# Will this change to a Trainium2 kernel pass its check?

The kernel runs 3 model parts in a row (vith, stable3, phimoe) on the 8 cores of one Trainium2 chip. It is written with Tile and Bass and kept as a source tree under src/, which a build step joins into one file. The check builds it, runs it in the instruction-level simulator with the race detector on, and compares the outputs with a reference. The source before the change passes.

## The change

~~~diff
--- a/src/common/attention.py
+++ b/src/common/attention.py
@@ -8,11 +8,10 @@
     heads: int
     scale: float
     causal: bool
-def prepare(k, qk, v, heads):
-    nc = k.nc
-    nc.gpsimd.memset(qk[64:128, :, :], 0.0)
-    nc.gpsimd.memset(qk[TOP : TOP + 1, heads:, :], 1.0)
-    nc.gpsimd.memset(v[:, :, :, E : E + 1], 1.0)
+def prepare(engine, qk, v, heads):
+    engine.memset(qk[64:128, :, :], 0.0)
+    engine.memset(qk[TOP : TOP + 1, heads:, :], 1.0)
+    engine.memset(v[:, :, :, E : E + 1], 1.0)
 def keys_of(c, tile):
     return (tile + 1) * 128 if c.causal else c.tokens
 def maxima(k, c, b, qk):
--- a/src/phimoe/plan.py
+++ b/src/phimoe/plan.py
@@ -2,7 +2,7 @@
 BUFS = [
     ("p.w_gate", c.CHUNKS * 2 * c.F * 2, "v.attn", "p.up", 1),
     ("p.w_up", c.CHUNKS * 2 * c.F * 2, "v.mlp0", "p.up", 1),
-    ("p.w_down", c.KD * c.D * 2, "s.two", "p.up", 1),
+    ("p.w_down", c.KD * c.D * 2, "p.up", "p.up", 1),
     ("p.cols16", 2 * c.CHUNKS * 2, "start", "v.qkv", 1),
     ("p.cols", 2 * c.CHUNKS * 4, "start", "p.up", 1),
     ("p.gates16", 4 * 2, "start", "p.up", 1),
--- a/src/phimoe/select.py
+++ b/src/phimoe/select.py
@@ -7,7 +7,7 @@
     mask, mask16 = k.sb("p.mask", [128, 2, c.EXPERTS], F32), k.sb("p.mask16", [128, 2, c.EXPERTS])
     nc.vector.tensor_scalar(mask[:].rearrange("p j x -> p (j x)"), flat, 0.0, None, op0=ALU.not_equal)
     nc.vector.tensor_copy(mask16[:], mask[:])
-    ps = k.ps("small", [128, 3, c.EXPERTS])
+    ps = k.ps("mid", [128, 3, c.EXPERTS])
     for j in range(2):
         nc.tensor.matmul(ps[:, j, :], lhsT=k.consts.upper[:], rhs=mask16[:, j, :], start=True, stop=j == 0)
         if j:
--- a/src/phimoe/sparse.py
+++ b/src/phimoe/sparse.py
@@ -6,28 +6,33 @@
 TILES += [(1, q, slice(0, 128), slice(128 * q - 448, 128 * q - 320)) for q in range(4, 7)]
 def scaled(k, out, ps, m):
     gain, bias = k["p.cols"][:, 0, m : m + 1], k["p.cols"][:, 1, m : m + 1]
-    if m % 3 == 2:
+    if m % 9 in (1, 3, 5, 7):
         k.nc.scalar.activation(out, ps, ACT.Identity, bias=bias, scale=gain)
     else:
         k.nc.vector.tensor_scalar(out, ps, gain, bias, op0=ALU.mult, op1=ALU.add)
-def picked(k):
+def picked(k, out):
     h, take = k["p.h"][:].rearrange("p j (q m) -> p j m q", m=c.CHUNKS), k["p.take"]
-    out = k.sb("p.picked", [128, c.CHUNKS, N])
     for q in range(0, c.CHUNKS, 4):
-        ps = k.ps("mid", [128, 4, N])
+        ps = k.ps("wide", [128, 4, N])
         for m in range(q, q + 4):
             for j in range(2):
                 k.nc.tensor.matmul(ps[:, m - q, :], lhsT=h[:, j, m, :], rhs=take[:, j, :], start=j == 0, stop=j == 1)
         for m in range(q, q + 4):
             scaled(k, out[:, m, :], ps[:, m - q, :], m)
-    return out
-def hidden(k, x):
+        yield range(q, q + 4)
+def hidden(k):
     nc = k.nc
+    x = k.sb("p.picked", [128, c.CHUNKS, N])
     both = [k.ps("mid", [128, c.KD, c.SLOTS]) for _ in range(2)]
-    for ps, w in zip(both, (k["p.w_gate"], k["p.w_up"])):
-        for e, q, part, cols in TILES:
-            for m in range(c.CHUNKS):
-                nc.tensor.matmul(ps[part, q, :], lhsT=w[:, e, m, cols], rhs=x[:, m, e * c.SLOTS : (e + 1) * c.SLOTS], start=m == 0, stop=m == c.CHUNKS - 1)
+    ahead = picked(k, x)
+    chunks = next(ahead)
+    while chunks is not None:
+        more = next(ahead, None)
+        for m in chunks:
+            for ps, w in zip(both, (k["p.w_gate"], k["p.w_up"])):
+                for i, (e, q, part, cols) in enumerate(TILES):
+                    nc.tensor.matmul(ps[part, q, :], lhsT=w[:, e, m, cols], rhs=x[:, m, e * c.SLOTS : (e + 1) * c.SLOTS], start=m == 0 and i == 0, stop=m == c.CHUNKS - 1, skip_group_check=True)
+        chunks = more
     silu, hid = k.sb("p.silu", [128, c.KD, c.SLOTS], F32), k.sb("p.hidden", [128, c.KD, c.SLOTS])
     nc.scalar.activation(silu[:], both[0][:], ACT.Silu)
     nc.vector.tensor_tensor(hid[:], both[1][:], silu[:], op=ALU.mult)
@@ -54,5 +59,5 @@
             nc.tensor.matmul(ps[:].rearrange("p s f -> p (s f)"), lhsT=give[:, j, :], rhs=rows[:, q * 512 : (q + 1) * 512], start=True, stop=True)
             (nc.scalar.copy if q % 2 else nc.vector.tensor_copy)(part[:, 2 * q : 2 * q + 2, j, :], ps[:])
 def run(k):
-    spread(k, down(k, hidden(k, picked(k))))
+    spread(k, down(k, hidden(k)))
 
--- a/src/schedule.py
+++ b/src/schedule.py
@@ -1,3 +1,4 @@
+from src.common.ctx import ACT
 from src.common.order import chain, run, take, weave
 from src.common.vectors import Vectors
 from src.phimoe import dense as p_dense
@@ -54,7 +55,7 @@
         if t < 6:
             v_qkv.project(k, t)
         if t:
-            v_qkv.add_bias(k, t - 1)
+            v_qkv.collect(k, t - 1)
         if t < 4:
             v_ln.normed(k, t + 2)
             v_ln.turned(k, t + 2)
@@ -62,6 +63,8 @@
             v_qkv.turn(k, t - 1)
         if t < 3:
             v_ln.statistics(k, t + 3)
+        if t == 3:
+            k.nc.scalar.preload_act_table(ACT.Exp)
     s_load.angles(k)
     p_load.vectors(k)
 def vith_attention(k):
@@ -71,6 +74,7 @@
     run(take(top, 2))
     k.vectors.turn()
     run(top)
+    v_fold.up(k)
     bias = s_fold.bias(k)
     weave(v_attn.weights(k, 1), v_attn.maxima(k, 2))
     run(take(bias, 1), v_attn.mix(k, 1))
@@ -78,10 +82,9 @@
     run(take(bias, 2), v_attn.mix(k, 2))
     v_ln.residual(k)
     weave(v_attn.weights(k, 0), take(bias, 6))
-    run(v_attn.mix(k, 0), p_select.prepare(k))
+    run(v_attn.mix(k, 0))
     return bias
 def vith_out(k, bias):
-    v_fold.up(k)
     run(v_out.project(k, 1))
     second = v_out.project(k, 2)
     run(take(second, 1))
@@ -89,8 +92,9 @@
     last = v_out.project(k, 0)
     run(take(last, 1))
     weave(last, v_out.normed(k, 2), take(bias, 5))
-    weave(v_out.normed(k, 0), (bias, 2), v_fold.up_gains(k))
+    weave(v_out.normed(k, 0), (bias, 2), (v_fold.up_gains(k), 2), p_select.prepare(k))
 def vith_mlp(k):
+    k.nc.scalar.preload_act_table(ACT.Gelu_apprx_tanh)
     s_fold.begin(k)
     fold = s_fold.chunks(k)
     weave((chain(v_mlp.up(k, 1), v_mlp.down(k, 1)), 2), take(fold, 5))
@@ -110,9 +114,10 @@
 def stable3_projections(k, up):
     s_qkv.begin(k)
     weave(s_qkv.run(k, 0), take(up, 5))
+    k.nc.scalar.preload_act_table(ACT.Exp)
     second = s_qkv.run(k, 1)
-    weave(s_attn.maxima(k, 0), take(second, 2), take(up, 3))
-    weave(s_attn.weights(k, 0), take(second, 2))
+    weave(s_attn.maxima(k, 0), take(second, 5), take(up, 3))
+    weave(s_attn.weights(k, 0), take(second, 3))
     run(s_attn.mix(k, 0), up)
     weave(second, v_finish.rows(k, 1), v_finish.rows(k, 2))
     run(v_finish.total(k, 0))
@@ -121,16 +126,14 @@
     k.sb("s.y", [128, 4, 320])
     for b in range(2):
         s_load.residual(k, b)
-    down = k.stream.pieces(*p_load.down(k))
-    weave(s_attn.maxima(k, 1), take(down, 5))
-    weave(s_attn.weights(k, 1), take(down, 5))
-    run(s_attn.mix(k, 1))
-    weave(s_out.run(k, 0), down)
+    run(s_attn.maxima(k, 1), s_attn.weights(k, 1), s_attn.mix(k, 1))
+    run(s_out.run(k, 0))
     p_norm.send(k)
     run(v_finish.rows(k, 0), s_out.run(k, 1))
-    v_finish.store(k)
     p_norm.run(k)
     p_norm.residual(k)
+    k.stream.load(*p_load.down(k))
+    v_finish.store(k)
     s_out.store(k)
 def phimoe(k):
     k.sb("p.part", [128, 8, 2, 256])
--- a/src/stable3/qkv.py
+++ b/src/stable3/qkv.py
@@ -3,7 +3,7 @@
 from src.stable3 import config as c
 from src.stable3 import ln
 def begin(k):
-    attention.prepare(k, k.sb("s.qk", [128, 2 * c.HEADS, c.TOKENS]), k.sb("s.val", [128, 4, c.HEADS, attention.V]), c.HEADS)
+    attention.prepare(k.nc.gpsimd, k.sb("s.qk", [128, 2 * c.HEADS, c.TOKENS]), k.sb("s.val", [128, 4, c.HEADS, attention.V]), c.HEADS)
 def turn(k, t, src, bias, rows):
     nc = k.nc
     cs, n = k["s.cs"], c.ROT
@@ -30,7 +30,8 @@
         for i in range(2):
             for m in range(c.CHUNKS):
                 k.pe = nc.tensor.matmul(ps[:, i, 0:480], lhsT=h[:, m, j * 128 : (j + 1) * 128], rhs=w[:, m, i, :], start=m == 0, stop=m == c.CHUNKS - 1)
-            yield
+                if m % 4 == 3:
+                    yield
         rows = k.sb("s.rows", [128, 2, c.HEADS, c.E])
         src = slots(ps[:])
         turn(k, t, src[:, :, 0 : c.HEADS], bias[:, :, 0 : c.HEADS], rows)
--- a/src/vith/fold.py
+++ b/src/vith/fold.py
@@ -8,11 +8,11 @@
         k.nc.vector.tensor_scalar_mul(folded[:, :, m, :], w[:, :, m, :], gain[:, m : m + 1])
 def biases(k):
     nc, w = k.nc, k["v.w_qkv"]
-    ps = k.ps("mid", [128, 3, c.WIDTH])
-    nc.tensor.matmul(ps[:], lhsT=k.consts.ones, rhs=k["v.b_row"][:], start=True, stop=False)
+    ps = k.ps("mid", [1, 3, c.WIDTH])
+    nc.tensor.matmul(ps[:], lhsT=k.consts.ones[:, 0:1], rhs=k["v.b_row"][:], start=True, stop=False)
     for m in range(c.CHUNKS):
-        nc.tensor.matmul(ps[:], lhsT=k["v.ga16"][:, 1, m : m + 1].to_broadcast([128, 128]), rhs=w[:, :, m, :], start=False, stop=m == c.CHUNKS - 1)
-    nc.scalar.copy(k.sb("v.bias", [128, 3, c.WIDTH], F32)[:], ps[:])
+        nc.tensor.matmul(ps[:], lhsT=k["v.ga16"][:, 1, m : m + 1], rhs=w[:, :, m, :], start=False, stop=m == c.CHUNKS - 1)
+    nc.scalar.copy(k.sb("v.bias", [1, 3, c.WIDTH])[:], ps[:])
 def up(k):
     nc, w = k.nc, k["v.w_up"]
     ps = k.ps("small", [128, c.HT])
--- a/src/vith/plan.py
+++ b/src/vith/plan.py
@@ -7,7 +7,7 @@
     ("v.w_down", c.HT * c.D * 2, "start", "v.mlp0", 1),
     ("v.w_fold", 3 * CH * c.WIDTH * 2, "start", "v.qkv", 1),
     ("v.b_row", 3 * c.WIDTH * 2, "start", "v.qkv", 1),
-    ("v.bias", 3 * c.WIDTH * 4, "start", "v.qkv", 1),
+    ("v.bias", 3 * c.WIDTH * 2, "start", "v.qkv", 1),
     ("v.ga16", 2 * CH * 2, "start", "v.qkv", 1),
     ("v.gain", CH * 4, "start", "v.qkv", 1),
     ("v.bup", c.HT * 4, "start", "v.mlp0", 1),
--- a/src/vith/qkv.py
+++ b/src/vith/qkv.py
@@ -3,14 +3,15 @@
 from src.vith import config as c
 def begin(k):
     rows = k.sb("v.rows", [128, 6, 3, c.HEADS, attention.V])
-    attention.prepare(k, k.sb("v.qk", [128, 2 * c.HEADS, c.TOKENS]), rows[:, :, 2], c.HEADS)
+    attention.prepare(k.nc.vector, k.sb("v.qk", [128, 2 * c.HEADS, c.TOKENS]), rows[:, :, 2], c.HEADS)
 def project(k, t):
     nc, w = k.nc, k["v.w_fold"]
     ps = k.t[f"v.ps{t}"] = k.ps("mid", [128, 3, c.HEADS, c.E])
     for m in range(c.CHUNKS):
-        nc.tensor.matmul(ps[:], lhsT=k[f"v.h1{t}"][:, m, :], rhs=w[:, :, m, :], start=m == 0, stop=m == c.CHUNKS - 1)
-def add_bias(k, t):
-    k.nc.vector.tensor_tensor(k["v.rows"][:, t, :, :, 0 : c.E], k[f"v.ps{t}"][:], k["v.bias"][:].rearrange("p s (h e) -> p s h e", e=c.E), op=ALU.add)
+        nc.tensor.matmul(ps[:], lhsT=k[f"v.h1{t}"][:, m, :], rhs=w[:, :, m, :], start=m == 0, stop=False)
+    nc.tensor.matmul(ps[:], lhsT=k.consts.ones, rhs=k["v.bias"][:], start=False, stop=True)
+def collect(k, t):
+    k.nc.scalar.copy(k["v.rows"][:, t, :, :, 0 : c.E], k[f"v.ps{t}"][:])
 def turn(k, t):
     tr = k.ps("mid", [128, 2, c.HEADS, 128], BF)
     for s in range(2):
~~~

## Review

The diff changes p.w_down's lifetime start in src/phimoe/plan.py, moves p_select.prepare and v_fold.up, and interleaves accumulation groups in hidden. Starting from src/schedule.py: where do the first phases begin, and what do they hold?

~~~text
$ cat -n src/schedule.py | sed -n '1,80p'
1	from src.common.order import chain, run, take, weave
2	from src.common.vectors import Vectors
3	from src.phimoe import dense as p_dense
4	from src.phimoe import finish as p_finish
5	from src.phimoe import load as p_load
6	from src.phimoe import norm_in as p_norm
7	from src.phimoe import select as p_select
8	from src.phimoe import sparse as p_sparse
9	from src.stable3 import attn as s_attn
10	from src.stable3 import fold as s_fold
11	from src.stable3 import ln as s_ln
12	from src.stable3 import load as s_load
13	from src.stable3 import out as s_out
14	from src.stable3 import qkv as s_qkv
15	from src.vith import attn as v_attn
16	from src.vith import config as vc
17	from src.vith import finish as v_finish
18	from src.vith import fold as v_fold
19	from src.vith import ln_in as v_ln
20	from src.vith import load as v_load
21	from src.vith import mlp as v_mlp
22	from src.vith import out as v_out
23	from src.vith import qkv as v_qkv
24	STAGES = ["start", "v.qkv", "v.attn", "v.out", "v.mlp", "v.mlp0", "s.one", "s.two", "p.up", "p.down", "end"]
25	def buffers(k):
26	    dram = lambda name, *shape: k.nc.dram_tensor(name, list(shape), k["dtype"])
27	    k.t["y0"] = [dram("y0", 3, 256, vc.D)] + [dram(f"y0_columns{b}", 256, 320) for b in (1, 2)]
28	    k.t["y1"] = dram("y1", 4, 128, 2560)
29	def vith_front(k):
30	    v_load.first_vectors(k)
31	    for t in range(2):
32	        v_load.tile(k, t)
33	    v_load.projections(k)
34	    for t in range(2, 6):
35	        v_load.tile(k, t)
36	    k.vectors = Vectors(k)
37	    v_qkv.begin(k)
38	    k.consts.rest(k)
39	    k.index("gpsimd")
40	    v_load.own_tokens(k)
41	    v_load.out_weights(k)
42	    s_load.weights(k)
43	    v_load.mlp_weights(k)
44	    v_ln.statistics(k, 0)
45	    v_ln.normed(k, 0)
46	    v_ln.turned(k, 0)
47	    v_ln.statistics(k, 1)
48	    v_fold.gains(k)
49	    v_ln.normed(k, 1)
50	    v_fold.biases(k)
51	    v_ln.turned(k, 1)
52	    v_ln.statistics(k, 2)
53	    for t in range(7):
54	        if t < 6:
55	            v_qkv.project(k, t)
56	        if t:
57	            v_qkv.add_bias(k, t - 1)
58	        if t < 4:
59	            v_ln.normed(k, t + 2)
60	            v_ln.turned(k, t + 2)
61	        if t:
62	            v_qkv.turn(k, t - 1)
63	        if t < 3:
64	            v_ln.statistics(k, t + 3)
65	    s_load.angles(k)
66	    p_load.vectors(k)
67	def vith_attention(k):
68	    s_load.out_weights(k)
69	    k.stream.load(*p_load.inner(k, "gate"))
70	    top = v_attn.maxima(k, 1)
71	    run(take(top, 2))
72	    k.vectors.turn()
73	    run(top)
74	    bias = s_fold.bias(k)
75	    weave(v_attn.weights(k, 1), v_attn.maxima(k, 2))
76	    run(take(bias, 1), v_attn.mix(k, 1))
77	    weave(v_attn.weights(k, 2), v_attn.maxima(k, 0))
78	    run(take(bias, 2), v_attn.mix(k, 2))
79	    v_ln.residual(k)
80	    weave(v_attn.weights(k, 0), take(bias, 6))
~~~

Lines 29-80 show vith_front building the folded bias before the projections, and vith_attention taking the bias fold beside the attention passes; the later phases lie further down. Reading on in src/schedule.py: where do the final stores fall, and what stands around the moved down load and p_select.prepare?

~~~text
$ cat -n src/schedule.py | sed -n '80,159p'
80	    weave(v_attn.weights(k, 0), take(bias, 6))
81	    run(v_attn.mix(k, 0), p_select.prepare(k))
82	    return bias
83	def vith_out(k, bias):
84	    v_fold.up(k)
85	    run(v_out.project(k, 1))
86	    second = v_out.project(k, 2)
87	    run(take(second, 1))
88	    weave(second, v_out.normed(k, 1))
89	    last = v_out.project(k, 0)
90	    run(take(last, 1))
91	    weave(last, v_out.normed(k, 2), take(bias, 5))
92	    weave(v_out.normed(k, 0), (bias, 2), v_fold.up_gains(k))
93	def vith_mlp(k):
94	    s_fold.begin(k)
95	    fold = s_fold.chunks(k)
96	    weave((chain(v_mlp.up(k, 1), v_mlp.down(k, 1)), 2), take(fold, 5))
97	    p_select.count(k)
98	    weave((v_mlp.up(k, 2), 2), take(fold, 2))
99	    down = v_mlp.down(k, 2)
100	    weave(take(down, 2), take(fold, 1))
101	    run(v_finish.total(k, 1))
102	    weave(down, s_ln.own(k, 0), take(fold, 2))
103	    up = k.stream.pieces(*p_load.inner(k, "up"))
104	    weave(v_mlp.up(k, 0), take(up, 3))
105	    down = v_mlp.down(k, 0)
106	    weave(take(down, 3), take(up, 2))
107	    run(v_finish.total(k, 2))
108	    weave(down, s_ln.own(k, 1), take(up, 1))
109	    return up
110	def stable3_projections(k, up):
111	    s_qkv.begin(k)
112	    weave(s_qkv.run(k, 0), take(up, 5))
113	    second = s_qkv.run(k, 1)
114	    weave(s_attn.maxima(k, 0), take(second, 2), take(up, 3))
115	    weave(s_attn.weights(k, 0), take(second, 2))
116	    run(s_attn.mix(k, 0), up)
117	    weave(second, v_finish.rows(k, 1), v_finish.rows(k, 2))
118	    run(v_finish.total(k, 0))
119	def stable3_output(k):
120	    k.sb("s.res", [128, 4, 320])
121	    k.sb("s.y", [128, 4, 320])
122	    for b in range(2):
123	        s_load.residual(k, b)
124	    down = k.stream.pieces(*p_load.down(k))
125	    weave(s_attn.maxima(k, 1), take(down, 5))
126	    weave(s_attn.weights(k, 1), take(down, 5))
127	    run(s_attn.mix(k, 1))
128	    weave(s_out.run(k, 0), down)
129	    p_norm.send(k)
130	    run(v_finish.rows(k, 0), s_out.run(k, 1))
131	    v_finish.store(k)
132	    p_norm.run(k)
133	    p_norm.residual(k)
134	    s_out.store(k)
135	def phimoe(k):
136	    k.sb("p.part", [128, 8, 2, 256])
137	    with k.tc.If(p_select.crowded(k)) as crowded:
138	        p_dense.run(k)
139	    with crowded.Else():
140	        p_sparse.run(k)
141	    p_finish.send(k)
142	    p_finish.total(k)
143	def run_all(k):
144	    buffers(k)
145	    vith_front(k)
146	    vith_out(k, vith_attention(k))
147	    up = vith_mlp(k)
148	    stable3_projections(k, up)
149	    stable3_output(k)
150	    phimoe(k)
~~~

The diff calls k.ps with the names small, mid and wide, and moves tiles between them. Following k.ps and k.sb from the diff: where are they defined, and which tile shapes do all callers of k.ps in src/ ask for?

~~~text
$ grep -rnE 'k\.ps\(|def ps|def sb|def __getitem__|preload_act_table|tile_pool|consts\.(ones|upper)' src
src/stable3/attn.py:12:    tr = k.ps("mid", [128, 5, 128], k["dtype"])
src/stable3/fold.py:21:    ps = k.ps("wide", [128, 2, 512])
src/stable3/qkv.py:29:        ps = k.ps("wide", [128, 2, 512])
src/stable3/qkv.py:40:        tr = k.ps("mid", [128, 2, c.HEADS, 128], k["dtype"])
src/stable3/out.py:13:        ps = k.ps("mid", [128, c.OWN])
src/common/norm.py:37:    ps = k.ps("small", [128, 2, n])
src/common/norm.py:38:    nc.tensor.matmul(ps[:], lhsT=k.consts.ones32[:], rhs=both[:], start=True, stop=True)
src/common/ctx.py:22:    def __getitem__(self, name):
src/common/ctx.py:27:    def sb(self, name, shape, dtype=BF):
src/common/ctx.py:30:    def ps(self, tag, shape, dtype=F32):
src/common/arena.py:37:        self.sb_cm = tc.tile_pool(name="arena", bufs=1)
src/common/arena.py:45:    def sb(self, name, shape, dtype=BF):
src/common/arena.py:52:    def ps(self, tag, shape, dtype):
src/common/vectors.py:16:        ps = k.ps("small", [128, N], BF)
src/common/attention.py:25:            s = k.ps("wide", [128, n])
src/common/attention.py:36:        row = k.ps("small", [128, 2, 2, 128])
src/common/attention.py:48:            s = k.ps("mid", [128, 2, 256])
src/common/attention.py:65:        av = k.ps("small", [128, 2, 2, 128])
src/vith/mlp.py:9:        ps = k.ps("mid", [128, 8, 32])
src/vith/mlp.py:19:        ps = k.ps("mid", [128, 2, 256])
src/vith/ln_in.py:5:    ps = k.ps("wide", [128, c.CHUNKS, 96], BF)
src/vith/ln_in.py:16:    ps = k.ps("wide", [128, c.CHUNKS, 128], BF)
src/vith/fold.py:11:    ps = k.ps("mid", [128, 3, c.WIDTH])
src/vith/fold.py:12:    nc.tensor.matmul(ps[:], lhsT=k.consts.ones, rhs=k["v.b_row"][:], start=True, stop=False)
src/vith/fold.py:18:    ps = k.ps("small", [128, c.HT])
src/vith/finish.py:7:    ps = k.ps("mid", [128, c.CHUNKS, 32])
src/vith/finish.py:16:    tr = k.ps("wide", [32, c.CHUNKS, 128], BF)
src/vith/qkv.py:9:    ps = k.t[f"v.ps{t}"] = k.ps("mid", [128, 3, c.HEADS, c.E])
src/vith/qkv.py:15:    tr = k.ps("mid", [128, 2, c.HEADS, 128], BF)
src/vith/out.py:8:    tr = k.ps("mid", [128, c.CHUNKS, 32], BF)
src/vith/out.py:15:    y = k.ps("mid", [128, c.CHUNKS, 32])
src/phimoe/sparse.py:17:        ps = k.ps("mid", [128, 4, N])
src/phimoe/sparse.py:26:    both = [k.ps("mid", [128, c.KD, c.SLOTS]) for _ in range(2)]
src/phimoe/sparse.py:39:        ps = k.ps("wide", [128, 2, 512])
src/phimoe/sparse.py:53:            ps = k.ps("mid", [128, 2, c.OWN])
src/phimoe/select.py:10:    ps = k.ps("small", [128, 3, c.EXPERTS])
src/phimoe/select.py:12:        nc.tensor.matmul(ps[:, j, :], lhsT=k.consts.upper[:], rhs=mask16[:, j, :], start=True, stop=j == 0)
src/phimoe/select.py:14:            nc.tensor.matmul(ps[:, j, :], lhsT=k.consts.ones_sq[:], rhs=mask16[:, 0, :], start=False, stop=True)
src/phimoe/select.py:16:        nc.tensor.matmul(ps[:, 2, :], lhsT=k.consts.ones_sq[:], rhs=mask16[:, j, :], start=j == 0, stop=j == 1)
src/phimoe/select.py:30:    tr = k.ps("mid", [128, 2, 128], BF)
(45 lines in all)
~~~

The k.ps lines show three tags, with small also used by the norm, fold, vectors and attention; lines 119-134 show p_norm.run before the new place of the down load. Hazards so far: PSUM slot lifetimes, placement of p.w_down, and reads without waits. Following src/common/arena.py:37-52 from that grep: how are slots and the stages of SBUF buffers placed?

~~~text
$ cat -n src/common/arena.py | sed -n '1,70p'
1	from concourse import mybir
2	from src.common.ctx import BF
3	CAPACITY = 212800
4	BANK = 2048
5	def fit(when, bufs, key):
6	    placed, out = [], {}
7	    for name, size, first, last, copies in sorted(bufs, key=lambda b: (key(b), b[0])):
8	        size = -(-size // 32) * 32 * copies
9	        a, b = when[first], when[last]
10	        assert a <= b, name
11	        at = 0
12	        for lo, hi in sorted((o, o + s) for o, s, x, y in placed if x <= b and a <= y):
13	            if at + size <= lo:
14	                break
15	            at = max(at, hi)
16	        placed.append((at, size, a, b))
17	        out[name] = at
18	    return out, max(o + s for o, s, _, _ in placed)
19	def solve(stages, bufs):
20	    when = {s: i for i, s in enumerate(stages)}
21	    span = lambda b: when[b[3]] - when[b[2]] + 1
22	    size = lambda b: b[1] * b[4]
23	    weigh = lambda seed: lambda b: -size(b) * span(b) ** 0.5 * (1.0 + (seed * 0.061 * (len(b[0]) * 7 + b[1] % 13) % 1.0) * (seed > 0))
24	    for key in (lambda b: -size(b), lambda b: (-span(b), -size(b)), lambda b: -span(b) * size(b), *(weigh(seed) for seed in range(60))):
25	        out, top = fit(when, bufs, key)
26	        if top <= CAPACITY:
27	            return out
28	    most = max((sum(-(-b[1] // 32) * 32 * b[4] for b in bufs if when[b[2]] <= i <= when[b[3]]), s) for s, i in when.items())
29	    raise ValueError(f"the plan needs {top} bytes of {CAPACITY}; the fullest stage holds {most}")
30	class Arena:
31	    def __init__(self, tc, stages, bufs, banks):
32	        names = [b[0] for b in bufs]
33	        assert len(set(names)) == len(names), "a buffer is planned twice"
34	        self.spec = {b[0]: b for b in bufs}
35	        self.offset = solve(stages, bufs)
36	        self.banks = banks
37	        self.sb_cm = tc.tile_pool(name="arena", bufs=1)
38	        self.ps_cm = tc.psum_pool(name="banks", bufs=1)
39	    def __enter__(self):
40	        self.sbuf, self.psum = self.sb_cm.__enter__(), self.ps_cm.__enter__()
41	        return self
42	    def __exit__(self, *exc):
43	        self.ps_cm.__exit__(*exc)
44	        self.sb_cm.__exit__(*exc)
45	    def sb(self, name, shape, dtype=BF):
46	        _, size, _, _, copies = self.spec[name]
47	        need = mybir.dt.size(dtype)
48	        for n in shape[1:]:
49	            need *= n
50	        assert need <= size, f"{name}: {need} bytes, planned {size}"
51	        return self.sbuf.tile(shape, dtype, name=name, tag=name, bufs=copies, offset=self.offset[name])
52	    def ps(self, tag, shape, dtype):
53	        first, copies, banks = self.banks[tag]
54	        pad = [shape[0], banks * BANK // mybir.dt.size(dtype)]
55	        return self.psum.tile(shape, dtype, name=tag, tag=tag, bufs=copies, offset=first * BANK, padded_shape=pad if len(shape) == 2 else None)
~~~

The grep listed src/phimoe/select.py:10, the count tile that the diff moves to mid. Reading the whole file: what does prepare hold, what does count read, in which shape and accumulation order are its matmuls, and who reads the result?

~~~text
$ cat -n src/phimoe/select.py | sed -n '1,60p'
1	from src.common.ctx import ALU, AX, BF, F32, I32
2	from src.phimoe import config as c
3	N = c.EXPERTS * c.SLOTS
4	def prepare(k):
5	    nc = k.nc
6	    gates, flat = k["p.gates"], k["p.gates"][:].rearrange("p j x -> p (j x)")
7	    mask, mask16 = k.sb("p.mask", [128, 2, c.EXPERTS], F32), k.sb("p.mask16", [128, 2, c.EXPERTS])
8	    nc.vector.tensor_scalar(mask[:].rearrange("p j x -> p (j x)"), flat, 0.0, None, op0=ALU.not_equal)
9	    nc.vector.tensor_copy(mask16[:], mask[:])
10	    ps = k.ps("small", [128, 3, c.EXPERTS])
11	    for j in range(2):
12	        nc.tensor.matmul(ps[:, j, :], lhsT=k.consts.upper[:], rhs=mask16[:, j, :], start=True, stop=j == 0)
13	        if j:
14	            nc.tensor.matmul(ps[:, j, :], lhsT=k.consts.ones_sq[:], rhs=mask16[:, 0, :], start=False, stop=True)
15	    for j in range(2):
16	        nc.tensor.matmul(ps[:, 2, :], lhsT=k.consts.ones_sq[:], rhs=mask16[:, j, :], start=j == 0, stop=j == 1)
17	    yield
18	    pos = k.sb("p.pos", [128, 3, c.EXPERTS], F32)
19	    nc.vector.tensor_copy(pos[:], ps[:])
20	    most = k.sb("p.most", [1, 1], F32)
21	    nc.vector.tensor_reduce(most[:], pos[0:1, 2, :], axis=AX.X, op=ALU.max)
22	    nc.vector.tensor_copy(k.sb("p.count", [1, 1], I32)[:], most[:])
23	    take, give = k.sb("p.take", [128, 2, N]), k.sb("p.give16", [128, 2, N])
24	    for j in range(2):
25	        for x in range(c.EXPERTS):
26	            at = slice(x * c.SLOTS, (x + 1) * c.SLOTS)
27	            for out, scale in ((take, mask), (give, gates)):
28	                nc.vector.tensor_scalar(out[:, j, at], k.consts.count[:, 0 : c.SLOTS], pos[:, j, x : x + 1], scale[:, j, x : x + 1], op0=ALU.is_equal, op1=ALU.mult)
29	    yield
30	    tr = k.ps("mid", [128, 2, 128], BF)
31	    for j in range(2):
32	        nc.tensor.transpose(tr[:, j, :], give[:, j, :], k.consts.eye[:])
33	    nc.vector.tensor_copy(k.sb("p.give", [128, 2, 128])[:], tr[:])
34	def count(k):
35	    k.t["p.tokens"] = k.nc.values_load(k["p.count"][0:1, 0:1], min_val=0, max_val=c.TOKENS)
36	def crowded(k):
37	    return k["p.tokens"] > c.SLOTS
~~~

The diff starts p.w_down at p.up instead of s.two and makes v.bias a bf16 row. Buffer lists and their lookups decide both: where are the lists and the banks set, and with which stages are the stable3 buffers listed?

~~~text
$ grep -rnE '^    \("[vsp]\.|BUFS|STAGES|\.ones|ones *=|^[A-Z_]+(, [A-Z_]+)* = ' src
src/main.py:10:ALL = ("core_a", "core_b", "hbm")
src/main.py:11:BANKS = {"wide": (0, 2, 2), "mid": (4, 3, 1), "small": (7, 1, 1)}
src/main.py:12:BUFS = consts.BUFS + vectors.BUFS + v_plan.BUFS + s_plan.BUFS + p_plan.BUFS
src/main.py:25:    with Arena(tc, schedule.STAGES, BUFS, BANKS) as k.arena:
src/stable3/config.py:2:TOKENS, D, HALF, E = 512, 2560, 1280, 80
src/stable3/config.py:3:BLOCKS = 2
src/stable3/config.py:4:HEADS = 4
src/stable3/config.py:5:WIDTH = HEADS * E
src/stable3/config.py:6:CHUNKS = HALF // 128
src/stable3/config.py:7:ROT = 10
src/stable3/config.py:8:OWN = D // 8
src/stable3/config.py:9:KO = D // 128
src/stable3/config.py:10:EPS = 1e-6
src/stable3/config.py:11:ATTN = Heads(name="s", tokens=TOKENS, heads=HEADS, scale=0.111803399, causal=True)
src/stable3/plan.py:2:CH = c.CHUNKS
src/stable3/plan.py:3:BUFS = [
src/stable3/plan.py:4:    ("s.w_qkv", 3 * 2 * CH * c.WIDTH * 2, "start", "v.mlp", 1),
src/stable3/plan.py:5:    ("s.w_o", c.KO * c.OWN * 2, "v.attn", "s.two", 1),
src/stable3/plan.py:6:    ("s.w_eff", CH * 2 * 480 * 2, "v.mlp", "s.one", 1),
src/stable3/plan.py:7:    ("s.bias", 2 * 480 * 4, "v.attn", "s.one", 1),
src/stable3/plan.py:8:    ("s.gain", 3 * c.WIDTH * 4, "v.mlp", "v.mlp", 2),
src/stable3/plan.py:9:    ("s.cs16", 2 * 4 * c.ROT * 2, "start", "s.two", 1),
src/stable3/plan.py:10:    ("s.cs", 2 * 4 * 2 * c.ROT * 4, "start", "s.two", 1),
src/stable3/plan.py:11:    ("s.ln.both", 2 * 32 * 4, "v.mlp", "v.mlp0", 2),
src/stable3/plan.py:12:    ("s.ln.sq", CH * 32 * 4, "v.mlp", "v.mlp0", 2),
src/stable3/plan.py:13:    ("s.ln.mean", 2 * 32 * 4, "v.mlp", "v.mlp0", 2),
src/stable3/plan.py:14:    ("s.ln.var", 32 * 4, "v.mlp", "v.mlp0", 2),
src/stable3/plan.py:15:    ("s.ln.rstd", 32 * 4, "v.mlp", "v.mlp0", 2),
src/stable3/plan.py:16:    ("s.ln.t", 32 * 4, "v.mlp", "v.mlp0", 2),
src/stable3/plan.py:17:    ("s.own", CH * 32 * 2, "v.mlp", "s.one", 2),
src/stable3/plan.py:18:    ("s.xn0", 8 * CH * 32 * 2, "v.mlp", "s.one", 1),
src/stable3/plan.py:19:    ("s.xn1", 8 * CH * 32 * 2, "v.mlp", "s.one", 1),
src/stable3/plan.py:20:    ("s.h", CH * 256 * 2, "s.one", "s.one", 1),
src/stable3/plan.py:21:    ("s.rot", 3 * 2 * 4 * 20 * 4, "s.one", "s.one", 2),
src/stable3/plan.py:22:    ("s.rows", 2 * c.WIDTH * 2, "s.one", "s.one", 2),
src/stable3/plan.py:23:    ("s.qk", 2 * c.HEADS * c.TOKENS * 2, "s.one", "s.two", 1),
src/stable3/plan.py:24:    ("s.val", 4 * c.HEADS * 96 * 2, "s.one", "s.two", 1),
src/stable3/plan.py:25:    ("s.nm", 2 * c.HEADS * 2, "s.one", "s.two", 2),
src/stable3/plan.py:26:    ("s.p", c.HEADS * 4 * 256 * 2, "s.one", "s.two", 1),
src/stable3/plan.py:27:    ("s.rec", 4 * 4, "s.one", "s.two", 2),
(179 lines in all)
~~~

Line 11 of src/main.py places wide on banks 0-3 with 2 copies, mid on 4-6 with 3, small on 7 with 1; select.py holds its count tile over one yield. The diff moves v_fold.up, a small tile at src/vith/fold.py:18, into vith_attention, after maxima 1 and before the first weights. Who reads that tile?

~~~text
$ cat -n src/vith/fold.py | sed -n '1,40p'
1	from src.common.ctx import ALU, F32
2	from src.vith import config as c
3	def gains(k):
4	    gain = k.sb("v.gain", [128, c.CHUNKS], F32)
5	    k.nc.vector.tensor_copy(gain[:], k["v.ga16"][:, 0, :])
6	    folded, w = k.sb("v.w_fold", [128, 3, c.CHUNKS, c.WIDTH]), k["v.w_qkv"]
7	    for m in range(c.CHUNKS):
8	        k.nc.vector.tensor_scalar_mul(folded[:, :, m, :], w[:, :, m, :], gain[:, m : m + 1])
9	def biases(k):
10	    nc, w = k.nc, k["v.w_qkv"]
11	    ps = k.ps("mid", [128, 3, c.WIDTH])
12	    nc.tensor.matmul(ps[:], lhsT=k.consts.ones, rhs=k["v.b_row"][:], start=True, stop=False)
13	    for m in range(c.CHUNKS):
14	        nc.tensor.matmul(ps[:], lhsT=k["v.ga16"][:, 1, m : m + 1].to_broadcast([128, 128]), rhs=w[:, :, m, :], start=False, stop=m == c.CHUNKS - 1)
15	    nc.scalar.copy(k.sb("v.bias", [128, 3, c.WIDTH], F32)[:], ps[:])
16	def up(k):
17	    nc, w = k.nc, k["v.w_up"]
18	    ps = k.ps("small", [128, c.HT])
19	    for t in range(c.HT):
20	        for m in range(c.CHUNKS):
21	            nc.tensor.matmul(ps[:, t : t + 1], lhsT=w[:, m, t * 128 : (t + 1) * 128], rhs=k.vectors.half("vith_b_m")[:, m : m + 1], start=m == 0, stop=m == c.CHUNKS - 1)
22	    nc.vector.tensor_tensor(k.sb("v.bup", [128, c.HT], F32)[:], ps[:], k.vectors.full("vith_b_up"), op=ALU.add)
23	def up_gains(k):
24	    for m in range(c.CHUNKS):
25	        k.nc.vector.tensor_scalar_mul(k["v.w_up"][:, m, :], k["v.w_up"][:, m, :], k.vectors.full("vith_g_m")[:, m : m + 1])
26	        yield
~~~

The vector engine reads the v_fold.up tile at src/vith/fold.py:22 within the same function, so it holds no small bank across attention. Following names in that file and the diff: what shape has consts.ones, when do the phimoe buffers live, what are TILES and SLOTS, and where are the advancing functions weave and take?

~~~text
$ grep -rnE '^    \("(p|c|v\.out|v\.w_up|v\.b|v\.own)|self\.ones|\bones\b|^TILES|SLOTS =|SLOTS,|^F, |^F =|EXPERTS =|EXPERTS,|KD|def (weave|take|run|ps|sb)\b' src
src/stable3/qkv.py:21:def run(k, b):
src/stable3/out.py:3:def run(k, b):
src/common/ctx.py:27:    def sb(self, name, shape, dtype=BF):
src/common/ctx.py:30:    def ps(self, tag, shape, dtype=F32):
src/common/arena.py:45:    def sb(self, name, shape, dtype=BF):
src/common/arena.py:52:    def ps(self, tag, shape, dtype):
src/common/order.py:1:def run(*stages):
src/common/order.py:5:def weave(*stages):
src/common/order.py:16:def take(stage, steps):
src/common/consts.py:8:        self.ones_sq, self.eye = square("ones_sq"), square("eye")
src/common/consts.py:9:        g.memset(self.ones_sq[:], 1.0)
src/common/consts.py:10:        g.affine_select(self.eye[:], self.ones_sq[:], pattern=[[1, 128]], compare_op=ALU.is_equal, fill=0.0, base=0, channel_multiplier=-1)
src/common/consts.py:11:        self.ones = self.ones_sq[0:1, :]
src/common/consts.py:15:        self.ones32 = square("ones32", F32)
src/common/consts.py:16:        g.memset(self.ones32[:], 1.0)
src/common/consts.py:23:        g.affine_select(self.upper[:], self.ones_sq[:], pattern=[[1, 128]], compare_op=ALU.is_ge, fill=0.0, base=0, channel_multiplier=-1)
src/vith/plan.py:6:    ("v.w_up", CH * c.HT * 128 * 2, "start", "v.mlp0", 1),
src/vith/plan.py:9:    ("v.b_row", 3 * c.WIDTH * 2, "start", "v.qkv", 1),
src/vith/plan.py:10:    ("v.bias", 3 * c.WIDTH * 4, "start", "v.qkv", 1),
src/vith/plan.py:13:    ("v.bup", c.HT * 4, "start", "v.mlp0", 1),
src/vith/fold.py:12:    nc.tensor.matmul(ps[:], lhsT=k.consts.ones, rhs=k["v.b_row"][:], start=True, stop=False)
src/phimoe/sparse.py:4:TILES = [(0, q, slice(0, 128), slice(128 * q, 128 * q + 128)) for q in range(3)]
src/phimoe/sparse.py:5:TILES += [(0, 3, slice(0, 64), slice(384, 448)), (1, 3, slice(64, 128), slice(0, 64))]
src/phimoe/sparse.py:6:TILES += [(1, q, slice(0, 128), slice(128 * q - 448, 128 * q - 320)) for q in range(4, 7)]
src/phimoe/sparse.py:26:    both = [k.ps("mid", [128, c.KD, c.SLOTS]) for _ in range(2)]
src/phimoe/sparse.py:31:    silu, hid = k.sb("p.silu", [128, c.KD, c.SLOTS], F32), k.sb("p.hidden", [128, c.KD, c.SLOTS])
src/phimoe/sparse.py:56:def run(k):
src/phimoe/config.py:2:EXPERTS = 2
src/phimoe/config.py:6:KD = EXPERTS * F // 128
src/phimoe/config.py:8:SLOTS = 64
src/phimoe/norm_in.py:16:def run(k):
src/phimoe/plan.py:3:    ("p.w_gate", c.CHUNKS * 2 * c.F * 2, "v.attn", "p.up", 1),
src/phimoe/plan.py:4:    ("p.w_up", c.CHUNKS * 2 * c.F * 2, "v.mlp0", "p.up", 1),
src/phimoe/plan.py:5:    ("p.w_down", c.KD * c.D * 2, "s.two", "p.up", 1),
src/phimoe/plan.py:6:    ("p.cols16", 2 * c.CHUNKS * 2, "start", "v.qkv", 1),
src/phimoe/plan.py:7:    ("p.cols", 2 * c.CHUNKS * 4, "start", "p.up", 1),
src/phimoe/plan.py:8:    ("p.gates16", 4 * 2, "start", "p.up", 1),
src/phimoe/plan.py:9:    ("p.gates", 4 * 4, "start", "p.up", 1),
src/phimoe/plan.py:10:    ("p.raw", 2 * 8 * c.IN * 2, "s.one", "p.up", 1),
src/phimoe/plan.py:11:    ("p.st", 2 * 5 * 6 * 4, "s.two", "p.up", 1),
(80 lines in all)
~~~

src/common/norm.py:37-38 appeared in the k.ps list as a small tile that a norm fills through a ones matmul, and the diff weaves p_select.prepare with v_out.normed(k, 0). What does the norm hold across its yields, and who reads its small tile?

~~~text
$ cat -n src/common/norm.py | sed -n '1,60p'
1	from src.common.ctx import ACT, ALU, AX, F32, I32
2	GUESS, STEP1, STEP2 = 0x5F1FFFF9, 0.703952253, 0.703952253 * 2.38924456
3	def inverse_root(k, tag, out, v):
4	    nc = k.nc
5	    t = k.sb(f"{tag}.t", list(out.shape), F32)
6	    bits = out.bitcast(I32)
7	    nc.vector.tensor_scalar(bits, v.bitcast(I32), 1, None, op0=ALU.logical_shift_right)
8	    nc.vector.tensor_scalar(bits, bits, -1, GUESS, op0=ALU.mult, op1=ALU.add)
9	    for square, rest in ((-STEP1, STEP2), (-0.5, 1.5), (-0.5, 1.5)):
10	        nc.vector.scalar_tensor_tensor(t[:], out, square, out, op0=ALU.mult, op1=ALU.mult)
11	        nc.vector.tensor_tensor(t[:], t[:], v, op=ALU.mult)
12	        nc.vector.scalar_tensor_tensor(out, t[:], rest, out, op0=ALU.add, op1=ALU.mult)
13	def row_statistics(k, tag, x, eps, groups):
14	    nc = k.nc
15	    n = x.shape[0]
16	    st = k.sb(f"{tag}.st", [n, groups, 6], F32)
17	    view = x.rearrange("p (g f) -> p g f", g=groups)
18	    for g in range(groups):
19	        nc.vector.bn_stats(st[:, g, :], view[:, g, :])
20	    mv, std = k.sb(f"{tag}.mv", [n, 2], F32), k.sb(f"{tag}.std", [n, 1], F32)
21	    nc.vector.bn_aggr(mv[:], st[:])
22	    nc.vector.tensor_scalar_add(std[:], mv[:, 1:2], eps)
23	    nc.scalar.activation(std[:], std[:], ACT.Sqrt)
24	    return mv, std
25	def rows(k, out, x, mv, std):
26	    k.nc.vector.reciprocal(std[:], std[:])
27	    k.nc.vector.tensor_scalar(out, x, mv[:, 0:1], std[:], op0=ALU.subtract, op1=ALU.mult)
28	def columns(k, tag, out, x, eps, width):
29	    nc = k.nc
30	    _, m, n = x.shape
31	    both = k.sb(f"{tag}.both", [128, 2, n], F32)
32	    sq = k.sb(f"{tag}.sq", [128, m, n], F32)
33	    nc.scalar.activation(sq[:], x, ACT.Square)
34	    nc.vector.tensor_reduce(both[:, 0, :], x.rearrange("p m n -> p n m"), axis=AX.X, op=ALU.add)
35	    nc.vector.tensor_reduce(both[:, 1, :], sq[:].rearrange("p m n -> p n m"), axis=AX.X, op=ALU.add)
36	    yield
37	    ps = k.ps("small", [128, 2, n])
38	    nc.tensor.matmul(ps[:], lhsT=k.consts.ones32[:], rhs=both[:], start=True, stop=True)
39	    mean, var = k.sb(f"{tag}.mean", [128, 2, n], F32), k.sb(f"{tag}.var", [128, n], F32)
40	    nc.vector.tensor_scalar_mul(mean[:], ps[:], 1.0 / width)
41	    nc.vector.tensor_tensor(var[:], mean[:, 0, :], mean[:, 0, :], op=ALU.mult)
42	    nc.vector.tensor_tensor(var[:], mean[:, 1, :], var[:], op=ALU.subtract)
43	    nc.vector.tensor_scalar(var[:], var[:], 0.0, eps, op0=ALU.max, op1=ALU.add)
44	    yield
45	    rstd = k.sb(f"{tag}.rstd", [128, n], F32)
46	    inverse_root(k, tag, rstd[:], var[:])
47	    yield
48	    wide = lambda v: v.unsqueeze(1).to_broadcast([128, m, n])
49	    nc.vector.tensor_tensor(sq[:], x, wide(mean[:, 0, :]), op=ALU.subtract)
50	    nc.vector.tensor_tensor(out, sq[:], wide(rstd[:]), op=ALU.mult)
~~~

src/common/norm.py:37 takes the single small bank after a yield, so the count tile in mid at src/phimoe/select.py:10 avoids holding that bank; ones is a one-partition row, and TILES share one bank. Next from p.w_down's new stage: which buffers end in s.two, and do the two store functions that now follow its load read any?

~~~text
$ grep -rnE '"(v\.attn|v\.out|v\.mlp|v\.mlp0|s\.one|s\.two)", "(s\.two|p\.up|p\.down|end)", [0-9]\)|\("p\.(mask|pos|most|count|take|give)|def store|dma_start\(.*(y|Y)|"start", "(s\.two|v\.attn|v\.out)"|\["(s\.y|s\.res|v\.fin|v\.y)' src
src/stable3/plan.py:5:    ("s.w_o", c.KO * c.OWN * 2, "v.attn", "s.two", 1),
src/stable3/plan.py:9:    ("s.cs16", 2 * 4 * c.ROT * 2, "start", "s.two", 1),
src/stable3/plan.py:10:    ("s.cs", 2 * 4 * 2 * c.ROT * 4, "start", "s.two", 1),
src/stable3/plan.py:23:    ("s.qk", 2 * c.HEADS * c.TOKENS * 2, "s.one", "s.two", 1),
src/stable3/plan.py:24:    ("s.val", 4 * c.HEADS * 96 * 2, "s.one", "s.two", 1),
src/stable3/plan.py:25:    ("s.nm", 2 * c.HEADS * 2, "s.one", "s.two", 2),
src/stable3/plan.py:26:    ("s.p", c.HEADS * 4 * 256 * 2, "s.one", "s.two", 1),
src/stable3/plan.py:27:    ("s.rec", 4 * 4, "s.one", "s.two", 2),
src/stable3/plan.py:28:    ("s.mix", 2 * c.WIDTH * 2, "s.one", "s.two", 2),
src/stable3/plan.py:29:    ("s.mown", 640 * 2, "s.one", "s.two", 2),
src/stable3/plan.py:30:    ("s.mt0", 8 * 640 * 2, "v.mlp0", "s.two", 1),
src/stable3/plan.py:31:    ("s.pairs", 8 * 128 * 2, "s.two", "s.two", 1),
src/stable3/plan.py:32:    ("s.mt1", 8 * 640 * 2, "s.one", "s.two", 1),
src/stable3/plan.py:33:    ("s.res", 4 * c.OWN * 2, "s.two", "s.two", 1),
src/stable3/plan.py:34:    ("s.y", 4 * c.OWN * 2, "s.two", "p.up", 1),
src/stable3/load.py:25:    k.nc.sync.dma_start(out=k["s.res"][:, 2 * b : 2 * b + 2, :], in_=k["y0"][b + 1][:, :].rearrange("(j p) n -> p j n", p=128))
src/stable3/out.py:5:    y, mt, w = k["s.y"], k[f"s.mt{b}"], k["s.w_o"]
src/stable3/out.py:19:        nc.vector.tensor_tensor(y[:, 2 * b + j, :], ps[:], k["s.res"][:, 2 * b + j, :], op=ALU.add)
src/stable3/out.py:20:def store(k):
src/stable3/out.py:23:    k.exchange.to_first("y1", all_, lambda r: [(place(r), k["s.y"][:])])
src/vith/plan.py:5:    ("v.w_o", CH * c.D * 2, "start", "v.out", 1),
src/vith/plan.py:14:    ("v.x", c.D * 2, "start", "v.attn", 1),
src/vith/plan.py:20:    ("v.xb", CH * 96 * 4, "start", "v.out", 1),
src/vith/plan.py:22:    ("v.rows", 6 * 6 * 96 * 2, "start", "v.attn", 1),
src/vith/plan.py:23:    ("v.qk", 4 * T * 2, "start", "v.attn", 1),
src/vith/plan.py:39:    ("v.y16", CH * 32 * 2, "v.mlp", "s.two", 3),
src/vith/plan.py:40:    ("v.yrows", 3 * c.D * 2, "s.one", "p.up", 1),
src/vith/plan.py:41:    ("v.twice", 2 * c.D * 2, "s.one", "s.two", 1),
src/vith/plan.py:45:        (f"v.mixr{b}", 8 * c.WIDTH * 2, "start", "v.out", 1),
src/vith/finish.py:21:    out = k["v.yrows"][:, b, :]
src/vith/finish.py:28:def store(k):
src/vith/finish.py:31:    k.exchange.to_first("y0", all_, lambda r: [(place(r), k["v.yrows"][:])])
src/phimoe/norm_in.py:7:    y = k["s.y"][:, 0:2, :]
src/phimoe/plan.py:3:    ("p.w_gate", c.CHUNKS * 2 * c.F * 2, "v.attn", "p.up", 1),
src/phimoe/plan.py:4:    ("p.w_up", c.CHUNKS * 2 * c.F * 2, "v.mlp0", "p.up", 1),
src/phimoe/plan.py:5:    ("p.w_down", c.KD * c.D * 2, "s.two", "p.up", 1),
src/phimoe/plan.py:10:    ("p.raw", 2 * 8 * c.IN * 2, "s.one", "p.up", 1),
src/phimoe/plan.py:11:    ("p.st", 2 * 5 * 6 * 4, "s.two", "p.up", 1),
src/phimoe/plan.py:12:    ("p.sts", 8 * 2 * 5 * 6 * 4, "s.one", "p.up", 1),
src/phimoe/plan.py:13:    ("p.stj", 2 * 32 * 6 * 4, "s.two", "p.up", 1),
(62 lines in all)
~~~

The diff gives start only to the first of eight tiles that share one bank and differ in columns or partitions (src/phimoe/sparse.py:4-6), with skip_group_check. Whether the other regions begin from zero depends on what start clears. Which pages or library lines state the reach of start over columns and partitions?

~~~text
$ grep -rnE 'skip_group_check|zero.?region|pending.?zero|start=True|start flag|`start`|accumulation group' docs
(library or docs, not printed)
~~~

s.y and v.yrows last to p.up, so the stores after the p.w_down load keep their bytes; docs/trainium-docs/memories/02-psum.md:14 says start clears one bank over the quadrants written, which sparse.py's first tile covers wholly. Open: do the mask and position buffers of p_select.prepare still live in v.out, and how does attention reduce its wide tiles?

~~~text
$ grep -rnE '\("p\.(mask|pos|most|count|take|give|h\b|picked|silu|hid|nor|res|own|all|mean|st)|^def (maxima|weights|mix)|    s = k\.ps|tensor_reduce\(|reduce_max|return self\.arena|= next\(|next\(s' src
src/stable3/attn.py:3:def maxima(k, b):
src/stable3/attn.py:5:def weights(k, b):
src/stable3/attn.py:7:def mix(k, b):
src/stable3/load.py:11:def weights(k):
src/common/norm.py:34:    nc.vector.tensor_reduce(both[:, 0, :], x.rearrange("p m n -> p n m"), axis=AX.X, op=ALU.add)
src/common/norm.py:35:    nc.vector.tensor_reduce(both[:, 1, :], sq[:].rearrange("p m n -> p n m"), axis=AX.X, op=ALU.add)
src/common/ctx.py:31:        return self.arena.ps(tag, shape, dtype)
src/common/order.py:10:                if next(stage[0], live) is live:
src/common/order.py:18:        if next(stage, take) is take:
src/common/attention.py:18:def maxima(k, c, b, qk):
src/common/attention.py:25:            s = k.ps("wide", [128, n])
src/common/attention.py:33:            nc.vector.reduce_max(nm[:, j, h : h + 1], s[:], axis=AX.X, negate=True)
src/common/attention.py:42:def weights(k, c, b, qk):
src/common/attention.py:48:            s = k.ps("mid", [128, 2, 256])
src/common/attention.py:62:def mix(k, c, b, v, out):
src/vith/attn.py:3:def maxima(k, b):
src/vith/attn.py:5:def weights(k, b):
src/vith/attn.py:7:def mix(k, b):
src/phimoe/sparse.py:15:    out = k.sb("p.picked", [128, c.CHUNKS, N])
src/phimoe/sparse.py:31:    silu, hid = k.sb("p.silu", [128, c.KD, c.SLOTS], F32), k.sb("p.hidden", [128, c.KD, c.SLOTS])
src/phimoe/norm_in.py:10:    st = k.sb("p.st", [128, 2, GROUPS, 6], F32)
src/phimoe/norm_in.py:14:    sts = k.sb("p.sts", [128, 8, 2, GROUPS, 6], F32)
src/phimoe/norm_in.py:15:    k.exchange.gather("p.sts", sts[:].rearrange("p r j g s -> p r (j g s)"), st[:].rearrange("p j g s -> p (j g s)"), "R p f -> S p R f")
src/phimoe/norm_in.py:19:    all_ = k.sb("p.stj", [128, 2, c.D // c.GROUP, 6], F32)
src/phimoe/norm_in.py:22:    k.exchange.wait("p.sts", nc.vector)
src/phimoe/norm_in.py:29:    shift, h = k.sb("p.shift", [128, 2], F32), k.sb("p.h", [128, 2, c.D])
src/phimoe/norm_in.py:36:    res = k.sb("p.res", [128, 2, c.OWN])
src/phimoe/plan.py:11:    ("p.st", 2 * 5 * 6 * 4, "s.two", "p.up", 1),
src/phimoe/plan.py:12:    ("p.sts", 8 * 2 * 5 * 6 * 4, "s.one", "p.up", 1),
src/phimoe/plan.py:13:    ("p.stj", 2 * 32 * 6 * 4, "s.two", "p.up", 1),
src/phimoe/plan.py:18:    ("p.res", 2 * c.OWN * 2, "s.two", "p.down", 1),
src/phimoe/plan.py:20:    ("p.mask", 4 * 4, "start", "p.up", 1),
src/phimoe/plan.py:21:    ("p.mask16", 4 * 2, "start", "p.up", 1),
src/phimoe/plan.py:22:    ("p.pos", 6 * 4, "start", "p.up", 1),
src/phimoe/plan.py:23:    ("p.most", 4, "start", "p.up", 1),
src/phimoe/plan.py:24:    ("p.count", 4, "start", "p.up", 1),
src/phimoe/plan.py:25:    ("p.take", 2 * 128 * 2, "start", "p.up", 1),
src/phimoe/plan.py:26:    ("p.give16", 2 * 128 * 2, "start", "p.up", 1),
src/phimoe/plan.py:27:    ("p.give", 2 * 128 * 2, "start", "p.up", 1),
src/phimoe/plan.py:28:    ("p.h", 2 * c.D * 2, "s.two", "p.up", 1),
(56 lines in all)
~~~

The last lines place p.mask, p.mask16, p.pos, p.most, p.count, p.take, p.give16 and p.give from start to p.up, so the later prepare stays inside their stages. They show each wide maxima tile read by reduce_max at attention.py:33, but not how slots are chosen while stable3 projections yield inside a group; that stays open.

## Verdict

1. The change moves p_select.prepare into the last weave of vith_out, its count tile from small to mid, delays p.w_down, makes v.bias a bf16 row added by matmul, and interleaves the sparse matmuls.
2. The risk that weighs most is a wait cycle. small has one copy on bank 7 (src/main.py:11). prepare holds its tile over a yield (select.py:10-19), and norm.py:37 takes small after its own yield. In small, the norm's matmul could wait for a copy standing behind it. In mid, the tile uses one of banks 4-6, so that cycle is gone.
3. v_fold.up reads its small tile at fold.py:22 within the same call, so it holds no bank over a yield.
4. The sparse tiles share a bank. The first of TILES covers partitions 0-127, and its start clears the bank over all four quadrants; the other columns then overwrite and later add. Groups stay disjoint in columns or quadrants.
5. p.w_down at p.up may share bytes with s.two buffers. The later stores read s.y and v.yrows, both planned to p.up.
6. The prepare buffers live from start to p.up. The bias row is one partition, as is consts.ones (consts.py:11), and has the contraction length 1 on both sides.
7. Open: stable3 projections now yield inside a group while holding wide. Slot choice, the queue order of the down load and the result of the arena fit were not worked out; likely harmless.

Forecast: passes.

## The check

~~~text
tile_stack_vith_stable3_phimoe.py: 37 modules, 1284 lines
Relative error of output 0 in the simulator: 3.503e-03
Relative error of output 1 in the simulator: 4.906e-03
Relative error of output 2 in the simulator: 5.947e-03
1 passed
~~~

## What the pass rests on

The changed kernel passed, but a pass does not show which choice carries it. The count tile in mid at src/phimoe/select.py:10 is the candidate, since src/common/norm.py:37 takes small after a yield while prepare is woven beside v_out.normed(k, 0). Following v_out.normed from src/schedule.py:92: how many yields come before columns there, and does any other small tile stand nearby?

~~~text
$ cat -n src/vith/out.py | sed -n '1,50p'
1	from src.common import norm
2	from src.common.ctx import ALU, BF, F32
3	from src.vith import config as c
4	def project(k, b):
5	    nc = k.nc
6	    k.exchange.wait(f"v.mixr{b}", nc.tensor)
7	    got = k[f"v.mixr{b}"][:].rearrange("t r f -> t (r f)")
8	    tr = k.ps("mid", [128, c.CHUNKS, 32], BF)
9	    for m in range(c.CHUNKS):
10	        nc.tensor.transpose(tr[:, m, :], got[:, m * 128 : (m + 1) * 128], k.consts.eye[0:32, 0:32])
11	    mixt = k.sb("v.mixt", [128, c.CHUNKS, 32])
12	    nc.vector.tensor_copy(mixt[:], tr[:])
13	    yield
14	    w = k["v.w_o"]
15	    y = k.ps("mid", [128, c.CHUNKS, 32])
16	    for m in range(c.CHUNKS):
17	        for i in range(c.CHUNKS):
18	            nc.tensor.matmul(y[:, m, :], lhsT=w[:, i, m * 128 : (m + 1) * 128], rhs=mixt[:, i, :], start=i == 0, stop=i == c.CHUNKS - 1)
19	        if m % 2:
20	            yield
21	    k.t[f"v.x2{b}"] = x2 = k.sb("v.x2", [128, c.CHUNKS, 32], F32)
22	    nc.vector.tensor_tensor(x2[:], y[:], k["v.xb"][:, :, 32 * b : 32 * b + 32], op=ALU.add)
23	def normed(k, b):
24	    x2 = k[f"v.x2{b}"]
25	    own = k.sb("v.h2own", [128, c.CHUNKS, 32])
26	    yield from norm.columns(k, "v.lm", own[:], x2[:], c.EPS, c.D)
27	    h2 = k.sb(f"v.h2{b}", [128, 8, c.CHUNKS, 32])
28	    k.exchange.gather(f"v.h2{b}", h2[:].rearrange("p r m t -> p r (m t)"), own[:].rearrange("p m t -> p (m t)"), "R p f -> S p R f")
29	    x2b = k.sb(f"v.x2b{b}", [128, c.CHUNKS, 32], F32)
30	    k.nc.vector.tensor_tensor(x2b[:], x2[:], k.vectors.full("vith_b_down").unsqueeze(2).to_broadcast([128, c.CHUNKS, 32]), op=ALU.add)
31	    yield
~~~

Following the weave in src/schedule.py to src/common/order.py:5, named in an earlier grep: in which order does one round advance its stages, and does a stage given alone move one yield per round?

~~~text
$ cat -n src/common/order.py | sed -n '1,25p'
1	def run(*stages):
2	    for stage in stages:
3	        for _ in stage:
4	            pass
5	def weave(*stages):
6	    live = [s if isinstance(s, tuple) else (s, 1) for s in stages]
7	    while live:
8	        for stage in list(live):
9	            for _ in range(stage[1]):
10	                if next(stage[0], live) is live:
11	                    live.remove(stage)
12	                    break
13	def chain(*stages):
14	    for stage in stages:
15	        yield from stage
16	def take(stage, steps):
17	    for _ in range(steps):
18	        if next(stage, take) is take:
19	            return
20	        yield
~~~

src/vith/out.py:26 goes straight into norm.columns with no earlier yield, and src/common/order.py:8-12 advances each untupled stage once per round, in listed order. So norm.py:37 stands between select.py:10 and select.py:19. Does putting the count tile back into the single small bank make those two wait on each other?

The mid tag of the count tile at select.py:10 keeps it apart from the norm's tile at norm.py:37. In round one of the last weave in vith_out, prepare fills its tile and yields. In round two the norm takes small, and its read at norm.py:40 and the norm's work after it stand on the vector engine ahead of the copy at select.py:19. With one small copy, the norm's matmul waits for that copy's release, and the copy waits behind the norm's vector work. Tile's scheduler should report a deadlock at the build.

~~~diff
--- a/src/phimoe/select.py
+++ b/src/phimoe/select.py
@@ -7,7 +7,7 @@
     mask, mask16 = k.sb("p.mask", [128, 2, c.EXPERTS], F32), k.sb("p.mask16", [128, 2, c.EXPERTS])
     nc.vector.tensor_scalar(mask[:].rearrange("p j x -> p (j x)"), flat, 0.0, None, op0=ALU.not_equal)
     nc.vector.tensor_copy(mask16[:], mask[:])
-    ps = k.ps("mid", [128, 3, c.EXPERTS])
+    ps = k.ps("small", [128, 3, c.EXPERTS])
     for j in range(2):
         nc.tensor.matmul(ps[:, j, :], lhsT=k.consts.upper[:], rhs=mask16[:, j, :], start=True, stop=j == 0)
         if j:
~~~

A deadlock is likely: Tile's scheduler should refuse the build, with the norm's small tile from src/common/norm.py:37 waiting for the slot held by the tile of src/phimoe/select.py:10, whose copy at line 19 comes later on the vector engine.

~~~text
tile_stack_vith_stable3_phimoe.py: 37 modules, 1284 lines
E   concourse.bass_interp.DeadlockException: Deadlock detected!
E   Tile small_1330 (needed by I-1331, InstMatmult from src/common/norm.py:38) is waiting for a slot of tag 'small' (without tag= or offset=, a tile's tag is its name) of pool 'banks' (bufs=1); all of that tag's slots are held by small_1324.
E   If the tiles on a line above must be live at the same time, raise bufs= for their tag or give some of them another tag.
E   If tiles on the same bytes must be live at the same time, give one of them other bytes, for example with offset= or a larger ring window.
Core 0 deadlocked waiting for tile slot small_1330 (space=PSUM, bytes=262144, tag=Some("small_banks_98")) in I-1331
(cores stuck: [0]; every core's waits and its program are in check.log)
1 failed
~~~

## Why

The change passes with p_select.prepare woven beside v_out.normed(k, 0) and its count tile (src/phimoe/select.py:10) in mid. Tag small has one copy (src/main.py:11). prepare copies its tile at select.py:19, after a yield; in between, src/common/norm.py:37 takes a small tile, and the vector read at norm.py:40 is written ahead of that copy. With only the count tile back in small, Tile's scheduler reported a deadlock at the build: small_1330, needed by the matmul of norm.py:38, waited for the slot of small_1324. The runs do not isolate the other parts, such as the interleaved sparse matmuls or the later p.w_down load. To carry away: here a count tile held over a yield while a woven norm took the same one-copy tag deadlocked; with another tag, or prepare run alone, the order held.

Read before the verdict: src/schedule.py:1-80, src/schedule.py:80-159, src/common/arena.py:1-70, src/phimoe/select.py:1-60, src/vith/fold.py:1-40, src/common/norm.py:1-60.
